# Will this change to a Trainium2 kernel pass its check?

The kernel runs 3 model parts in a row (beit, qwen317, starcoder3) on the 8 cores of one Trainium2 chip. It is written with Tile and Bass and kept as a source tree under src/, which a build step joins into one file. The check builds it, runs it in the instruction-level simulator with the race detector on, and compares the outputs with a reference. The source before the change passes.

## The change

~~~diff
--- /dev/null
+++ b/src/common/gains.py
@@ -0,0 +1,11 @@
+from src.common.types import AF, OP
+def merge(k, w, g, chunks, at, ready):
+    nc, s = k.nc, k.s
+    ready(nc.scalar)
+    ready(nc.vector)
+    for c in range(chunks):
+        b = c + chunks
+        nc.scalar.activation(w[:, b], w[:, b], AF.Copy, scale=g[:, b:b + 1]).then_inc(s.gw, 1)
+        nc.vector.wait_ge(s.gw, at + c + 1)
+        nc.vector.scalar_tensor_tensor(w[:, c], w[:, c], g[:, c:c + 1], w[:, b], op0=OP.mult, op1=OP.add).then_inc(s.gd, 1)
+
--- a/src/common/norm.py
+++ b/src/common/norm.py
@@ -60,15 +60,14 @@
 def rms_finish(k, at, x, g, d, eps, out):
     nc, s, n, q = k.nc, k.s, at.n, at.dve
     _, t, c = x.shape
-    many = out.shape[2] // c
-    xg = block(k.t.nx, t, many * c)
     across(k, n, q, t)
-    twice = x if many == 1 else x.unsqueeze(2).to_broadcast([128, t, many, c])
-    split = (lambda v: v) if many == 1 else (lambda v: v.rearrange("p t (m c) -> p t m c", m=many))
-    nc.vector.tensor_tensor(split(xg), twice, split(long(g, t)), op=OP.mult).then_inc(s.nd, 1)
+    if g is not None:
+        xg = block(k.t.nx, t, c)
+        nc.vector.tensor_tensor(xg, x, long(g, t), op=OP.mult).then_inc(s.nd, 1)
+        x, q = xg, q + 1
     rstd(k, at, n, t, d, eps)
     nc.vector.wait_ge(s.na, at.norm + 1)
-    nc.vector.wait_ge(s.nd, q + 1)
-    nc.vector.tensor_tensor(out, xg, wide(k.t.nrstd[:, :t], many * c), op=OP.mult).then_inc(s.nd, 1)
-    return at._replace(n=n + 1, norm=at.norm + 1, dve=q + 2)
+    nc.vector.wait_ge(s.nd, q)
+    nc.vector.tensor_tensor(out, x, wide(k.t.nrstd[:, :t], c), op=OP.mult).then_inc(s.nd, 1)
+    return at._replace(n=n + 1, norm=at.norm + 1, dve=q + 1)
 
--- a/src/common/sems.py
+++ b/src/common/sems.py
@@ -13,8 +13,8 @@
         bs=one("bs"), bm=one("bm"), br=one("br"), bx=one("bx"),
         sx=one("sx"), sr=one("sr"), sp=one("sp"),
         nd=one("nd"), na=one("na"),
-        ha=one("ha"), hm=one("hm"),
         rd=one("rd"), ra=one("ra"),
+        gw=one("gw"), gd=one("gd"),
         res=one("res"),
         end=many("end", 2),
         got=many("got", EXCHANGES), sent=many("sent", EXCHANGES),
--- a/src/common/types.py
+++ b/src/common/types.py
@@ -8,6 +8,4 @@
     soft: int = 0
     norm: int = 0
     dve: int = 0
-    hid: int = 0
-    xs: int = 0
 
--- a/src/qwen317/plan.py
+++ b/src/qwen317/plan.py
@@ -11,10 +11,11 @@
     *stack(arena.QWEN_W, 0, 4, ("qqkv_w", [128, 16, 512], BF), ("qo_w", [128, 2, 2048], BF)),
     *stack(arena.QWEN_W + 24_576, 0, 5, ("qgu_w", [128, 2, 16, 768], BF), ("qdown_w", [128, 6, 2048], BF)),
     *stack(A + 62_720, 0, 4, ("qcg", [128, 2, 3, 128], F32), ("qsg", [128, 2, 3, 128], F32), ("qcs", [128, 2, 2, 64], BF), ("qg", [128, 2, 128], BF)),
-    *stack(A + 42_752, 3, 5, ("qhall", [128, 256, 16], BF)),
+    *stack(A + 42_752, 3, 4, ("qz", [128, 256, 8], BF)),
+    *stack(A + 42_752, 5, 5, ("qhall", [128, 256, 16], BF)),
     *stack(A + 10_240, 4, 5, ("qgot", [128, 2, 2048], BF), ("qx", [128, 32, 16], F32)),
     *stack(A + 24_576, 4, 5, ("qpart", [128, 2, 2048], BF)),
-    *stack(A + 50_944, 3, 5, ("qhs", [128, 32, 16], BF)),
+    *stack(A + 50_944, 3, 5, ("qhs", [128, 32, 16], BF), ("qzs", [128, 32, 8], BF)),
     *stack(arena.BEIT_W, 4, 4, ("qn", [128, 2, 3, 128], F32), ("qsw", [128, 2, 3, 128], F32), ("qrot", [128, 2, 384], BF), ("qjunk", [128, 2, 3, 128], BF), ("qv", [128, 2, 3, 128], F32), ("qkt", [128, 3, 256], BF),
            ("qval", [128, 2, 128], BF), ("qp", [128, 4, 256], BF), ("qpts", [128, 2, 512], BF), ("qmix", [128, 2, 256], BF)),
     *stack(A, 5, 5, ("qact", [128, 2, 768], F32), ("qhr", [128, 2, 768], BF)),
--- a/src/qwen317/qkv.py
+++ b/src/qwen317/qkv.py
@@ -1,14 +1,13 @@
 from src.common.arena import narrow16, wide
 from src.common.evac import by_act
 from src.common.matmul import accumulate, flip
-from src.common.stream import landed
 from src.common.types import AF, OP
 def product(k, at, m, x):
     nc, s, t, w = k.nc, k.s, k.t, at.w
     nc.tensor.wait_ge(s.got[x], 16)
-    landed(k, nc.tensor, "qwq", "qwk", "qwv")
+    nc.tensor.wait_ge(s.gd, 8)
     nc.tensor.wait_ge(s.fw[w % 2], 2 * (w // 2))
-    accumulate(k, wide(k, w)[:, :512], lambda j: t.qhall[:, m * 128:m * 128 + 128, j], lambda j: t.qqkv_w[:, j, :], 16).then_inc(s.pw, 2)
+    accumulate(k, wide(k, w)[:, :512], lambda j: t.qz[:, m * 128:m * 128 + 128, j], lambda j: t.qqkv_w[:, j, :], 8).then_inc(s.pw, 2)
     nc.scalar.wait_ge(s.pw, 2 * w + 2)
     nc.scalar.copy(t.qn[:, m].rearrange("t h d -> t (h d)"), wide(k, w)[:, :384]).then_inc(s.ra, 1)
     nc.scalar.copy(t.qval[:, m, :], wide(k, w)[:, 384:512]).then_inc(s.fw[w % 2], 2)
--- a/src/qwen317/tokens.py
+++ b/src/qwen317/tokens.py
@@ -4,9 +4,9 @@
 from src.qwen317.plan import vec
 def arrive(k, at, x, y):
     nc, s, t = k.nc, k.s, k.t
-    at = norm.rms_finish(k, at, y, vec(k, "qwen317_g_a"), 1024, 0, t.qhs[:])
+    at = norm.rms_finish(k, at, y, None, 1024, 0, t.qzs[:])
     nc.gpsimd.wait_ge(s.nd, at.dve)
-    exchange.gather(k, x, spread(t.qhall[:]), t.qhs[:].rearrange("p (m t) c -> p m (t c)", t=16))
+    exchange.gather(k, x, spread(t.qz[:]), t.qzs[:].rearrange("p (m t) c -> p m (t c)", t=16))
     return at
 def keep(k, at, y):
     nc, s, t = k.nc, k.s, k.t
@@ -22,10 +22,9 @@
     nc.vector.tensor_tensor(t.qx[:, own, :], t.qx[:, own, :], sums, op=OP.add).then_inc(s.fn[n % 4], 1)
     nc.vector.wait_ge(s.fn[n % 4], n // 4 + 1)
     return norm.rms_sum(k, at._replace(n=n + 1), t.qx[:, own, :])
-def enter_finish(k, at, m, x, sent):
+def enter_finish(k, at, m, x):
     nc, s, t = k.nc, k.s, k.t
     own = slice(16 * m, 16 * m + 16)
-    nc.vector.wait_ge(s.sent[sent], 16)
     at = norm.rms_finish(k, at, t.qx[:, own, :], vec(k, "qwen317_g_m"), 2048, 0, t.qhs[:, own, :])
     nc.gpsimd.wait_ge(s.nd, at.dve)
     exchange.gather(k, x, spread(t.qhall[:])[:, m:m + 1], t.qhs[:, own, :].rearrange("p (m t) c -> p m (t c)", t=16))
--- a/src/schedule.py
+++ b/src/schedule.py
@@ -2,7 +2,9 @@
 from src.beit import attention as b_attn, mlp as b_mlp, plan as beit, qkv as b_qkv, residual as b_res
 from src.common import arena, consts, exchange, norm, sems, stream, vectors
 from src.common.evac import by_act, by_dve
+from src.common.gains import merge
 from src.common.rows import rows
+from src.common.stream import landed
 from src.common.types import At, BF, F32
 from src.common.warm import warm
 from src.qwen317 import attention as q_attn, mlp as q_mlp, plan as qwen, qkv as q_qkv, tables, tokens as q_tok
@@ -54,7 +56,7 @@
     stream.issue(k, beit.loads(k, 1))
     stream.issue(k, qwen.loads(k, 0))
     stream.issue(k, qwen.loads(k, 1, (s.got[7], 16)))
-    stream.issue(k, qwen.loads(k, 2, (s.got[12], 16)))
+    stream.issue(k, qwen.loads(k, 2))
 def section(k):
     nc, s, t = k.nc, k.s, k.t
     begin(k)
@@ -75,7 +77,6 @@
     at = b_mlp.enter_center(k, at, last)
     warm(k, at.n, 2)
     at = b_mlp.enter_finish(k, at, 3, last)
-    tables.build(k)
     at = b_mlp.enter_sum(k, at, (2,), rest)
     warm(k, at.n, 3)
     at = b_mlp.enter_center(k, at, rest)
@@ -92,6 +93,8 @@
         at = b_mlp.turn(k, at, i, made[m])
         at = b_mlp.down(k, at, m, i, n, i)
     b_mlp.send(k, 5, last, (at.w - 2, at.w - 1))
+    tables.build(k)
+    merge(k, t.qqkv_w, qwen.vec(k, "qwen317_g_a"), 8, 0, lambda eng: landed(k, eng, "qwq", "qwk", "qwv"))
     for m in (0, 1):
         made[m] = at.n
         at = b_mlp.up(k, at, m, 4)
@@ -145,13 +148,13 @@
         warm(k, at.n, 3)
         at = q_tok.enter_sum(k, at, m, 9 + m)
         warm(k, at.n, 2)
-        at = q_tok.enter_finish(k, at, m, 11 + m, 7)
+        at = q_tok.enter_finish(k, at, m, 11 + m)
     at = rows(k, at, t.by[:], t.brows[:], by_done, (by_act, by_act))
     y0_ends = (at.n - 2, at.n - 1)
     warm(k, at.n, 4)
     nc.gpsimd.wait_ge(s.got[12], 16)
     publish(k, 8, k.y[0], t.brows[:], y0_ends)
-    stream.issue(k, star.loads(k, 0, (beit_done, attention_done)))
+    stream.issue(k, star.loads(k, 0, (beit_done, attention_done, (s.got[12], 16))))
     made = []
     for m in range(2):
         at = q_mlp.up(k, at, m, 11 + m)
~~~

## Review

The change folds the qwen317_g_a gain into the weights and moves 8-chunk exchange tiles, waits and streaming. Nothing of src/ has been printed yet. What order of engine work does src/schedule.py set around tables.build and the stream issues?

~~~text
$ cat -n src/schedule.py | sed -n '1,80p'
1	from types import SimpleNamespace
2	from src.beit import attention as b_attn, mlp as b_mlp, plan as beit, qkv as b_qkv, residual as b_res
3	from src.common import arena, consts, exchange, norm, sems, stream, vectors
4	from src.common.evac import by_act, by_dve
5	from src.common.rows import rows
6	from src.common.types import At, BF, F32
7	from src.common.warm import warm
8	from src.qwen317 import attention as q_attn, mlp as q_mlp, plan as qwen, qkv as q_qkv, tables, tokens as q_tok
9	from src.starcoder3 import mlp as s_mlp, plan as star, tokens as s_tok
10	def run(tc, ins, outs):
11	    nc = tc.nc
12	    base = -(-nc.sbuf_base // 32) * 32
13	    with nc.sbuf_tensor("arena", [128, arena.SBUF // 2], BF), nc.psum_tensor("psum", [128, 4096], F32) as psum:
14	        t = arena.place(nc, base, consts.ROWS + beit.ROWS + qwen.ROWS + star.ROWS)
15	        k = SimpleNamespace(tc=tc, nc=nc, ins=ins, outs=outs, s=sems.take(tc), t=t, psum=psum, load={}, dmas=0)
16	        k.y = [nc.dram_tensor(f"y{i}", list(outs[i].shape), BF) for i in range(2)]
17	        tensors = lambda names: [getattr(t, n)[:] for n in names] + [psum[:, :]]
18	        done = {(k.s.end[0], 3): tensors(n for n in vars(t) if n not in star.LATE)}
19	        done |= {(k.s.got[x], 16): [y[:, :]] for x, y in zip((8, 17), k.y)}
20	        with tc.tile_critical(name="first", done=done):
21	            at = section(k)
22	            finish(k, 0, (nc.tensor, nc.scalar, nc.vector))
23	        for out, y in zip(outs, k.y):
24	            nc.sync.dma_start(out[:, :], y[:, :])
25	        done = {(k.s.end[1], 4): tensors(n for n in star.USED if n[:4] != "sout")}
26	        done |= {(k.s.got[24 + i], 16): [getattr(t, f"sout{i}")[:]] for i in range(6)}
27	        with tc.tile_critical(name="last", done=done):
28	            star_mlp(k, at)
29	            finish(k, 1, (nc.tensor, nc.scalar, nc.vector, nc.gpsimd))
30	        for m in range(2):
31	            for i in range(3):
32	                nc.sync.dma_start(outs[2][128 * m:128 * m + 128, 1024 * i:1024 * i + 1024], getattr(t, f"sout{3 * m + i}")[:])
33	def finish(k, i, engines):
34	    for eng in engines:
35	        eng.drain().then_inc(k.s.end[i], 1)
36	def begin(k):
37	    nc, s, t = k.nc, k.s, k.t
38	    stream.issue(k, beit.loads(k, 0))
39	    vectors.load(k, nc.scalar, s.vec, t.bvec, [f"beit_{n}" for n in beit.VECTORS[:2]])
40	    for i, n in enumerate("qkv"):
41	        nc.scalar.dma_start(t.bbias[:, i * 128:i * 128 + 128], k.ins[f"beit_b_{n}"][:].unsqueeze(0)).then_inc(s.vec, 16)
42	    norm.table(k)
43	    consts.build(k)
44	    nc.tensor.wait_ge(s.cp, 2)
45	    nc.tensor.wait_ge(s.cd, 6)
46	    warm(k, 0, 20)
47	    vectors.load(k, nc.gpsimd, s.vec2, t.bvec[:, 16:], [f"beit_{n}" for n in beit.VECTORS[2:]])
48	    nc.gpsimd.dma_start(t.brow[:], k.ins["beit_b_up"][:].unsqueeze(0)).then_inc(s.vec2, 16)
49	    vectors.load(k, nc.gpsimd, s.vec2, t.qvec, qwen.VECTORS)
50	    qwen.small(k, nc.gpsimd)
51	    for row, n in ((t.srow, "up"), (t.sbias, "down")):
52	        nc.gpsimd.dma_start(row[:], k.ins[f"starcoder3_b_{n}"][:].unsqueeze(0)).then_inc(s.vec2, 16)
53	    k.pid = nc.sync.partition_id()
54	    stream.issue(k, beit.loads(k, 1))
55	    stream.issue(k, qwen.loads(k, 0))
56	    stream.issue(k, qwen.loads(k, 1, (s.got[7], 16)))
57	    stream.issue(k, qwen.loads(k, 2, (s.got[12], 16)))
58	def section(k):
59	    nc, s, t = k.nc, k.s, k.t
60	    begin(k)
61	    at, turned = b_qkv.run(k, At())
62	    b_qkv.vectors(k)
63	    at = b_res.start(k, at)
64	    nc.gpsimd.wait_ge(s.pn, at.n)
65	    exchange.grant(k, 0)
66	    nc.gpsimd.wait_ge(s.credit[0], 16)
67	    b_attn.ready(k, turned)
68	    at = b_attn.run(k, at, (3, 4, 0, 1, 2), {3: (0, (3,)), 4: (1, (4,)), 2: (2, (0, 1, 2))})
69	    return beit_mlp(k, at)
70	def beit_mlp(k, at):
71	    nc, s, t = k.nc, k.s, k.t
72	    last, rest, made = (3, 4), (0, 1, 2), {}
73	    at = b_mlp.enter_sum(k, at, (0, 1), last)
74	    warm(k, at.n, 2)
75	    at = b_mlp.enter_center(k, at, last)
76	    warm(k, at.n, 2)
77	    at = b_mlp.enter_finish(k, at, 3, last)
78	    tables.build(k)
79	    at = b_mlp.enter_sum(k, at, (2,), rest)
80	    warm(k, at.n, 3)
~~~

Lines 1-80 show issue of qwen.loads parts 0 to 2 at lines 55-57, part 2 behind got[12], and tables.build at line 78. They do not show where merge's neighbours lie. What does beit_mlp run after line 80, and which exchanges and sends does the Qwen part use?

~~~text
$ cat -n src/schedule.py | sed -n '78,157p'
78	    tables.build(k)
79	    at = b_mlp.enter_sum(k, at, (2,), rest)
80	    warm(k, at.n, 3)
81	    at = b_mlp.enter_center(k, at, rest)
82	    nc.tensor.wait_ge(s.vec2, b_qkv.VEC2)
83	    made[3] = at.n
84	    at = b_mlp.up(k, at, 3, 3)
85	    at = b_mlp.enter_finish(k, at, 4, rest)
86	    b_mlp.activate(k, 0, made[3])
87	    made[4] = at.n
88	    at = b_mlp.up(k, at, 4, 3)
89	    b_mlp.activate(k, 1, made[4])
90	    for i, m in enumerate(last):
91	        n = at.n
92	        at = b_mlp.turn(k, at, i, made[m])
93	        at = b_mlp.down(k, at, m, i, n, i)
94	    b_mlp.send(k, 5, last, (at.w - 2, at.w - 1))
95	    for m in (0, 1):
96	        made[m] = at.n
97	        at = b_mlp.up(k, at, m, 4)
98	        b_mlp.activate(k, 2 + m, made[m])
99	    y = t.by[:, 48:, :]
100	    norm.table(k)
101	    at = b_mlp.leave(k, at, 5, last)
102	    at = norm.rms_sum(k, at, y)
103	    n = at.n
104	    at = b_mlp.turn(k, at, 2, made[0])
105	    at = b_mlp.down(k, at, 0, 2, n, 2)
106	    at = q_tok.arrive(k, at, 7, y)
107	    made[2] = at.n
108	    at = b_mlp.up(k, at, 2, 4)
109	    b_mlp.activate(k, 4, made[2])
110	    for i, m in ((3, 1), (4, 2)):
111	        n = at.n
112	        at = b_mlp.turn(k, at, i, made[m])
113	        at = b_mlp.down(k, at, m, i, n, 2)
114	    b_mlp.send(k, 6, rest, range(at.w - 3, at.w))
115	    exchange.grant(k, 1)
116	    warm(k, at.n, 8)
117	    return qwen_layer(k, at, y, (s.pw, 2 * at.w))
118	def publish(k, x, y, out, ends):
119	    for n in ends:
120	        k.nc.gpsimd.wait_ge(k.s.fn[n % 4], n // 4 + 1)
121	    exchange.gather_rows(k, x, y[:, :].rearrange("(m r p) f -> m r p f", p=16, r=8), out)
122	def qwen_layer(k, at, y, beit_done):
123	    nc, s, t = k.nc, k.s, k.t
124	    u = at.soft
125	    norm.table(k)
126	    for m in range(2):
127	        at = q_qkv.product(k, at, m, 7)
128	        at = q_qkv.rotate(k, at, m)
129	    nc.gpsimd.wait_ge(s.credit[1], 16)
130	    for m in range(2):
131	        n = at.n
132	        at = q_qkv.turn(k, at, m)
133	        at = q_attn.score(k, at, m, n)
134	    for m in range(2):
135	        at = q_attn.mix(k, at, m, u + 2 * m)
136	        if m == 0:
137	            for eng in (nc.scalar, nc.vector):
138	                eng.wait_ge(s.sent[6], 16)
139	        at = q_attn.project(k, at, m, at.n - 1, 9 + m)
140	    attention_done = (s.pw, 2 * at.w)
141	    at = q_tok.keep(k, at, y)
142	    at = b_mlp.leave(k, at, 6, (0, 1, 2))
143	    by_done = (s.nd, at.dve)
144	    for m in range(2):
145	        warm(k, at.n, 3)
146	        at = q_tok.enter_sum(k, at, m, 9 + m)
147	        warm(k, at.n, 2)
148	        at = q_tok.enter_finish(k, at, m, 11 + m, 7)
149	    at = rows(k, at, t.by[:], t.brows[:], by_done, (by_act, by_act))
150	    y0_ends = (at.n - 2, at.n - 1)
151	    warm(k, at.n, 4)
152	    nc.gpsimd.wait_ge(s.got[12], 16)
153	    publish(k, 8, k.y[0], t.brows[:], y0_ends)
154	    stream.issue(k, star.loads(k, 0, (beit_done, attention_done)))
155	    made = []
156	    for m in range(2):
157	        at = q_mlp.up(k, at, m, 11 + m)
~~~

The second half of the schedule shows arrive at line 106, product at line 127 and star.loads at line 154. The memory plan is wanted, because the diff moves the first phase of qhall and adds qz and qzs. What offsets, phases and loads does src/qwen317/plan.py give to the tiles?

~~~text
$ cat -n src/qwen317/plan.py | sed -n '1,75p'
1	from src.common import arena
2	from src.common.arena import stack
3	from src.common.stream import by_features, by_rows
4	from src.common.types import BF, F32
5	VECTORS = ("qwen317_g_a", "qwen317_g_m", "starcoder3_g_m", "starcoder3_b_m")
6	STARTS = (0, 16, 32, 56, 80)
7	A = arena.ACTS
8	ROWS = [
9	    *stack(4_096, 0, 9, ("qvec", [128, 80], BF), ("qvecf", [128, 80], F32), ("qms", [128, 2, 3], F32), ("qy", [128, 32, 16], BF)),
10	    *stack(A + 62_720, 5, 9, ("qrows", [32, 2048], BF)),
11	    *stack(arena.QWEN_W, 0, 4, ("qqkv_w", [128, 16, 512], BF), ("qo_w", [128, 2, 2048], BF)),
12	    *stack(arena.QWEN_W + 24_576, 0, 5, ("qgu_w", [128, 2, 16, 768], BF), ("qdown_w", [128, 6, 2048], BF)),
13	    *stack(A + 62_720, 0, 4, ("qcg", [128, 2, 3, 128], F32), ("qsg", [128, 2, 3, 128], F32), ("qcs", [128, 2, 2, 64], BF), ("qg", [128, 2, 128], BF)),
14	    *stack(A + 42_752, 3, 5, ("qhall", [128, 256, 16], BF)),
15	    *stack(A + 10_240, 4, 5, ("qgot", [128, 2, 2048], BF), ("qx", [128, 32, 16], F32)),
16	    *stack(A + 24_576, 4, 5, ("qpart", [128, 2, 2048], BF)),
17	    *stack(A + 50_944, 3, 5, ("qhs", [128, 32, 16], BF)),
18	    *stack(arena.BEIT_W, 4, 4, ("qn", [128, 2, 3, 128], F32), ("qsw", [128, 2, 3, 128], F32), ("qrot", [128, 2, 384], BF), ("qjunk", [128, 2, 3, 128], BF), ("qv", [128, 2, 3, 128], F32), ("qkt", [128, 3, 256], BF),
19	           ("qval", [128, 2, 128], BF), ("qp", [128, 4, 256], BF), ("qpts", [128, 2, 512], BF), ("qmix", [128, 2, 256], BF)),
20	    *stack(A, 5, 5, ("qact", [128, 2, 768], F32), ("qhr", [128, 2, 768], BF)),
21	    *stack(A + 20_480, 5, 5, ("qhidt", [128, 2, 768], BF)),
22	]
23	def loads(k, part, gate=None):
24	    ins, t = k.ins, k.t
25	    if part == 0:
26	        for n, a, b in (("q", 0, 256), ("k", 256, 384), ("v", 384, 512)):
27	            w = ins[f"qwen317_w_{n}"].rearrange("(h p j) n -> h p j n", p=128, j=8)
28	            yield f"qw{n}", [(t.qqkv_w[:, 8 * h:8 * h + 8, a:b], w[h]) for h in range(2)], gate
29	        yield "qo_w", by_rows(t.qo_w, ins["qwen317_w_o"], 1024), gate
30	    if part < 2:
31	        n = ("gate", "up")[part]
32	        yield f"qw{n}", [d for h in range(2) for d in by_features(t.qgu_w[:, part, 8 * h:8 * h + 8, :], ins[f"qwen317_w_{n}"], h)], gate
33	    else:
34	        yield "qdown", by_rows(t.qdown_w, ins["qwen317_w_down"], 1024), gate
35	def small(k, eng):
36	    ins, t, sem = k.ins, k.t, k.s.vec2
37	    for i, n in enumerate(("cos", "sin")):
38	        eng.dma_start(t.qcs[:, i], ins[f"qwen317_{n}"].rearrange("(m t) d -> t m d", t=128)).then_inc(sem, 16)
39	    for i, n in enumerate(("g_qn", "g_kn")):
40	        eng.dma_start(t.qg[:, i], ins[f"qwen317_{n}"][:].unsqueeze(0).to_broadcast([128, 128])).then_inc(sem, 16)
41	def vec(k, name):
42	    i = VECTORS.index(name)
43	    return k.t.qvecf[:, STARTS[i]:STARTS[i + 1]]
~~~

With the diff, those lines place qz at A+42752 and qzs after qhs. How do issue, landed and gates work in src/common/stream.py?

~~~text
$ cat -n src/common/stream.py | sed -n '1,60p'
1	from src.common.sems import LOADS
2	def issue(k, loads):
3	    nc, ring = k.nc, k.s.ld
4	    for name, dmas, gate in loads:
5	        if gate is not None:
6	            nc.sync.wait_ge(*gate)
7	        for dst, src in dmas:
8	            i = k.dmas
9	            if i >= LOADS:
10	                nc.sync.wait_ge(ring[i % LOADS], 16 * (i // LOADS))
11	            nc.sync.dma_start(dst, src).then_inc(ring[i % LOADS], 16)
12	            k.dmas = i + 1
13	        k.load[name] = (k.dmas - min(len(dmas), LOADS), k.dmas)
14	def landed(k, eng, *names):
15	    for name in names:
16	        for i in range(*k.load[name]):
17	            eng.wait_ge(k.s.ld[i % LOADS], 16 * (i // LOADS + 1))
18	def by_features(dst, w, h):
19	    rows = w.rearrange("(h p j) n -> h j p n", p=128, j=8)
20	    return [(dst[:, j, :], rows[h, j]) for j in range(8)]
21	def by_rows(dst, w, cols):
22	    rows = w.rearrange("(c p) n -> c p n", p=128)
23	    return [(dst[:, c, a:a + cols], rows[c, :, a:a + cols]) for c in range(rows.shape[0]) for a in range(0, w.shape[1], cols)]
~~~

In src/schedule.py the old tokens functions feed exchange 7 and exchanges 11 and 12. What do arrive, keep, enter_sum and enter_finish of src/qwen317/tokens.py read and write?

~~~text
$ cat -n src/qwen317/tokens.py | sed -n '1,50p'
1	from src.common import exchange, norm
2	from src.common.matmul import fold
3	from src.common.types import OP
4	from src.qwen317.plan import vec
5	def arrive(k, at, x, y):
6	    nc, s, t = k.nc, k.s, k.t
7	    at = norm.rms_finish(k, at, y, vec(k, "qwen317_g_a"), 1024, 0, t.qhs[:])
8	    nc.gpsimd.wait_ge(s.nd, at.dve)
9	    exchange.gather(k, x, spread(t.qhall[:]), t.qhs[:].rearrange("p (m t) c -> p m (t c)", t=16))
10	    return at
11	def keep(k, at, y):
12	    nc, s, t = k.nc, k.s, k.t
13	    nc.vector.tensor_copy(t.qx[:].rearrange("p t (h j) -> p t h j", h=2), y.unsqueeze(2).to_broadcast([128, 32, 2, 8])).then_inc(s.nd, 1)
14	    return at._replace(dve=at.dve + 1)
15	def enter_sum(k, at, m, x):
16	    nc, s, t, n = k.nc, k.s, k.t, at.n
17	    own = slice(16 * m, 16 * m + 16)
18	    nc.tensor.wait_ge(s.got[x], 16)
19	    sums = fold(k, n, [t.qgot[:, m, :]], 16)
20	    nc.vector.wait_ge(s.nd, at.dve)
21	    nc.vector.wait_ge(s.pn, n + 1)
22	    nc.vector.tensor_tensor(t.qx[:, own, :], t.qx[:, own, :], sums, op=OP.add).then_inc(s.fn[n % 4], 1)
23	    nc.vector.wait_ge(s.fn[n % 4], n // 4 + 1)
24	    return norm.rms_sum(k, at._replace(n=n + 1), t.qx[:, own, :])
25	def enter_finish(k, at, m, x, sent):
26	    nc, s, t = k.nc, k.s, k.t
27	    own = slice(16 * m, 16 * m + 16)
28	    nc.vector.wait_ge(s.sent[sent], 16)
29	    at = norm.rms_finish(k, at, t.qx[:, own, :], vec(k, "qwen317_g_m"), 2048, 0, t.qhs[:, own, :])
30	    nc.gpsimd.wait_ge(s.nd, at.dve)
31	    exchange.gather(k, x, spread(t.qhall[:])[:, m:m + 1], t.qhs[:, own, :].rearrange("p (m t) c -> p m (t c)", t=16))
32	    return at
33	def leave(k, at, m, x_in):
34	    nc, s, t, n = k.nc, k.s, k.t, at.n
35	    own = slice(16 * m, 16 * m + 16)
36	    nc.tensor.wait_ge(s.got[x_in], 16)
37	    sums = fold(k, n, [t.qgot[:, m, :]], 16)
38	    nc.vector.wait_ge(s.pn, n + 1)
39	    nc.vector.tensor_tensor(t.qy[:, own, :], t.qx[:, own, :], sums, op=OP.add).then_inc(s.fn[n % 4], 1)
40	    nc.vector.wait_ge(s.fn[n % 4], n // 4 + 1)
41	    return at._replace(n=n + 1)
42	def spread(hall):
43	    return hall.rearrange("p (m r t) c -> p m r (t c)", r=8, t=16)
~~~

Hazards: the merge reads of qvecf (line 43 of src/qwen317/plan.py), dropped sent[7], star gates, qzs neighbours, engines blocked on landing, rounding. What does tables.build wait for and signal?

~~~text
$ cat -n src/qwen317/tables.py | sed -n '1,40p'
1	from src.common.types import OP
2	from src.qwen317.config import SCALE
3	def build(k):
4	    nc, s, t = k.nc, k.s, k.t
5	    nc.vector.tensor_copy(t.qvecf[:], t.qvec[:])
6	    for m in range(2):
7	        for h in range(3):
8	            g = t.qg[:, h // 2]
9	            scale = SCALE if h < 2 else 1.0
10	            for a, sign in ((0, -scale), (64, scale)):
11	                here, there = slice(a, a + 64), slice(64 - a, 128 - a)
12	                nc.vector.scalar_tensor_tensor(t.qcg[:, m, h, here], t.qcs[:, 0, m], scale, g[:, here], op0=OP.mult, op1=OP.mult)
13	                last = nc.vector.scalar_tensor_tensor(t.qsg[:, m, h, here], t.qcs[:, 1, m], sign, g[:, there], op0=OP.mult, op1=OP.mult)
14	    last.then_inc(s.cd, 1)
~~~

tables.build holds no wait; its nc.vector copy into qvecf at line 5 carries no increment, and line 14 alone adds one to cd. In the change, merge's nc.scalar activation reads qvecf through g directly afterwards. What do turn, down, send and activate of src/beit/mlp.py put on nc.scalar and nc.vector before merge?

~~~text
$ cat -n src/beit/mlp.py | sed -n '1,75p'
1	from src.beit import residual
2	from src.beit.plan import vec
3	from src.common import exchange, norm
4	from src.common.arena import narrow, narrow16, wide
5	from src.common.evac import by_act, by_dve
6	from src.common.matmul import accumulate, flip, fold
7	from src.common.stream import landed
8	from src.common.types import AF
9	def own(k, tiles):
10	    return slice(16 * tiles[0], 16 * tiles[-1] + 16)
11	def enter_sum(k, at, x_in, tiles):
12	    nc, t, n, o = k.nc, k.t, at.n, own(k, tiles)
13	    for x in x_in:
14	        nc.tensor.wait_ge(k.s.got[x], 16)
15	    sums = fold(k, n, [t.bgot[:, m, :] for m in tiles], 8)
16	    at = residual.add(k, at._replace(n=n + 1), n, sums, "ls_a", o.start, o.stop, t.bxt[:, o, :])
17	    return norm.ln_sum(k, at, t.bxt[:, o, :])
18	def enter_center(k, at, tiles):
19	    return norm.ln_center(k, at, k.t.bxt[:, own(k, tiles), :], 1024)
20	def enter_finish(k, at, x, tiles):
21	    nc, s, t, o = k.nc, k.s, k.t, own(k, tiles)
22	    at = norm.ln_finish(k, at, vec(k, "g_m"), vec(k, "b_m"), 1024, 0, t.bhs[:, o, :])
23	    nc.gpsimd.wait_ge(s.nd, at.dve)
24	    exchange.gather(k, x, t.bhall[:, 8 * o.start:8 * o.stop, :].rearrange("p (m r t) c -> p m r (t c)", r=8, t=16),
25	                    t.bhs[:, o, :].rearrange("p (m t) c -> p m (t c)", t=16))
26	    return residual.add_bias(k, at, o.start, o.stop)
27	def up(k, at, m, x):
28	    nc, s, t, n = k.nc, k.s, k.t, at.n
29	    nc.tensor.wait_ge(s.got[x], 16)
30	    landed(k, nc.tensor, "bup_w")
31	    nc.tensor.wait_ge(s.fn[n % 4], n // 4)
32	    accumulate(k, narrow(k, n), lambda j: t.bhall[:, m * 128:m * 128 + 128, j], lambda j: t.bup_w[:, j, :], 8, t.brow[:]).then_inc(s.pn, 1)
33	    return at._replace(n=n + 1)
34	def activate(k, i, n):
35	    nc, s = k.nc, k.s
36	    nc.scalar.wait_ge(s.pn, n + 1)
37	    nc.scalar.activation(k.t.bhr[:, i % 2, :], narrow(k, n), AF.Gelu_apprx_tanh).then_inc(s.fn[n % 4], 1)
38	def turn(k, at, i, made):
39	    n = at.n
40	    k.nc.tensor.wait_ge(k.s.fn[made % 4], made // 4 + 1)
41	    flip(k, n, k.t.bhr[:, i % 2, :], 4)
42	    by_dve(k, k.t.bhidt[:, i % 2, :], narrow16(k, n)[:, :512], (k.s.pn, n + 1), k.s.fn[n % 4])
43	    return at._replace(n=n + 1)
44	def down(k, at, m, i, turned, sent):
45	    nc, s, t, w = k.nc, k.s, k.t, at.w
46	    landed(k, nc.tensor, "bdown_w")
47	    nc.tensor.wait_ge(s.fn[turned % 4], turned // 4 + 1)
48	    nc.tensor.wait_ge(s.fw[w % 2], 2 * (w // 2))
49	    for h in range(2):
50	        cols = slice(h * 512, h * 512 + 512)
51	        accumulate(k, wide(k, w)[:, cols], lambda c: t.bhidt[:, i % 2, c * 128:c * 128 + 128], lambda c: t.bdown_w[:, c, cols], 4).then_inc(s.pw, 1)
52	        (nc.scalar if h else nc.vector).wait_ge(s.sent[sent], 16)
53	        (by_act if h else by_dve)(k, t.bpart[:, m, cols], wide(k, w)[:, cols], (s.pw, 2 * w + 1 + h), s.fw[w % 2])
54	    return at._replace(w=w + 1)
55	def send(k, x, tiles, ends):
56	    nc, s, t = k.nc, k.s, k.t
57	    for w in ends:
58	        nc.gpsimd.wait_ge(s.fw[w % 2], 2 * (w // 2) + 2)
59	    a, b = tiles[0], tiles[-1] + 1
60	    exchange.scatter(k, x, t.bgot[:, a:b, :], t.bpart[:, a:b, :])
61	def leave(k, at, x_in, tiles):
62	    t, n, o = k.t, at.n, own(k, tiles)
63	    k.nc.tensor.wait_ge(k.s.got[x_in], 16)
64	    sums = fold(k, n, [t.bgot[:, m, :] for m in tiles], 8)
65	    return residual.add(k, at._replace(n=n + 1), n, sums, "ls_m", o.start, o.stop, t.by[:, o, :])
~~~

Lines 61-62 of src/schedule.py call run and vectors of src/beit/qkv.py. What cd counts do they reach, and does nc.scalar wait there on a later cd?

~~~text
$ cat -n src/beit/qkv.py | sed -n '1,70p'
1	from src.beit import ln
2	from src.beit.plan import vec
3	from src.beit.config import SCALE
4	from src.common.arena import narrow, narrow16
5	from src.common.matmul import accumulate, flip
6	from src.common.stream import landed
7	from src.common.types import AF, OP
8	from src.common.warm import warm
9	VEC, VEC2 = 16 * 5, 16 * 17
10	ORDER = "S0 S1 X0 T0 X1 T1 B0 S2 X2 W0 Q0 T2 S3 X3 W1 Q1 F0 T3 S4 X4 W2 Q2 F1 T4 W3 Q3 F2 W4 Q4 F3 F4".split()
11	def run(k, at):
12	    nc, s, t = k.nc, k.s, k.t
13	    groups = [g for g in ORDER if g[0] in "BTQF"]
14	    slot = {(g[0], int(g[1])): at.n + i for i, g in enumerate(groups)}
15	    nc.vector.wait_ge(s.vec, VEC)
16	    nc.vector.tensor_copy(t.bvecf[:, :16], t.bvec[:, :16]).then_inc(s.cd, 1)
17	    for g in ORDER:
18	        kind, m = g[0], int(g[1])
19	        if kind == "S":
20	            ln.stats(k, m)
21	        elif kind == "X":
22	            ln.scale(k, m, slot)
23	        elif kind == "W":
24	            done = sum(x[0] in "BTQF" for x in ORDER[:ORDER.index(g)])
25	            warm(k, at.n + done, 2)
26	        elif kind == "T":
27	            ln.turn(k, m, slot["T", m])
28	        elif kind == "B":
29	            fold_norm(k, slot["B", 0])
30	        elif kind == "Q":
31	            product(k, m, slot["Q", m], slot["T", m], slot["B", 0])
32	        else:
33	            turn_heads(k, m, slot["F", m], slot["Q", m])
34	    return at._replace(n=at.n + len(groups)), [slot["F", m] for m in range(5)]
35	def vectors(k):
36	    nc, s, t = k.nc, k.s, k.t
37	    nc.vector.wait_ge(s.vec2, VEC2)
38	    nc.vector.tensor_copy(t.bvecf[:, 16:], t.bvec[:, 16:]).then_inc(s.cd, 1)
39	    nc.vector.wait_ge(s.cd, 10)
40	    nc.vector.tensor_tensor(t.lsbo[:], vec(k, "ls_a"), vec(k, "b_o"), op=OP.mult).then_inc(s.cd, 1)
41	    nc.vector.tensor_tensor(t.lsbd[:], vec(k, "ls_m"), vec(k, "b_down"), op=OP.mult).then_inc(s.cd, 1)
42	def fold_norm(k, n):
43	    nc, s, t = k.nc, k.s, k.t
44	    nc.tensor.wait_ge(s.vec, VEC)
45	    landed(k, nc.tensor, "bwq", "bwk", "bwv")
46	    nc.tensor.wait_ge(s.fn[n % 4], n // 4)
47	    bias = vec(k, "b_a", f32=False)
48	    bank = narrow(k, n)[:, :384]
49	    accumulate(k, bank, lambda j: bias[:, j:j + 1].to_broadcast([128, 128]), lambda j: t.bqkv_w[:, :, j, :], 8, t.bbias[:]).then_inc(s.pn, 1)
50	    nc.vector.wait_ge(s.pn, n + 1)
51	    nc.vector.tensor_copy(t.bbiasf[:], bank).then_inc(s.fn[n % 4], 1)
52	    for eng, half in ((nc.vector, range(5)), (nc.scalar, range(5, 8))):
53	        eng.wait_ge(s.pn, n + 1)
54	        eng.wait_ge(s.cd, 7)
55	        for j in half:
56	            w, g = t.bqkv_w[:, :, j, :], vec(k, "g_a")[:, j:j + 1]
57	            last = nc.vector.tensor_scalar(w, w, g, None, op0=OP.mult) if eng is nc.vector else nc.scalar.activation(w, w, AF.Copy, scale=g)
58	        last.then_inc(s.cd, 1)
59	def product(k, m, n, turned, bias):
60	    nc, s, t = k.nc, k.s, k.t
61	    nc.tensor.wait_ge(s.fn[n % 4], n // 4)
62	    nc.tensor.wait_ge(s.fn[turned % 4], turned // 4 + 1)
63	    nc.tensor.wait_ge(s.cd, 9)
64	    bank = narrow(k, n)[:, :384]
65	    accumulate(k, bank, lambda j: t.bh0[:, j, m * 128:m * 128 + 128], lambda j: t.bqkv_w[:, :, j, :], 8).then_inc(s.pn, 1)
66	    nc.vector.wait_ge(s.pn, n + 1)
67	    nc.vector.wait_ge(s.fn[bias % 4], bias // 4 + 1)
68	    nc.vector.tensor_tensor(t.bqkv[:, m, :], bank, t.bbiasf[:], op=OP.add).then_inc(s.fn[n % 4], 1)
69	def turn_heads(k, m, n, made):
70	    nc, s, t = k.nc, k.s, k.t
~~~

The star loads are called at line 154 of src/schedule.py with a tuple the change makes longer, and star tiles may take over Qwen memory. What do the rows and loads of src/starcoder3/plan.py say?

~~~text
$ cat -n src/starcoder3/plan.py | sed -n '1,60p'
1	from src.common import arena
2	from src.common.arena import stack
3	from src.common.stream import by_features, by_rows
4	from src.common.types import BF, F32
5	A, Q = arena.ACTS, arena.QWEN_W
6	ROWS = [
7	    *stack(14_848, 0, 9, ("srow", [1, 768], BF)),
8	    *stack(6_144, 0, 9, ("sbias", [1, 3072], BF)),
9	    *stack(arena.BEIT_W, 5, 7, ("sup0_w", [128, 16, 768], BF)),
10	    *stack(Q, 5, 7, ("sup1_w", [128, 8, 768], BF), ("sdown0_w", [128, 2, 3072], BF)),
11	    *stack(Q + 24_576, 6, 7, ("shall", [128, 256, 24], BF), ("sdown1_w", [128, 4, 3072], BF), ("sgot", [128, 2, 3072], BF)),
12	    *stack(A + 33_280, 6, 7, ("sx", [128, 32, 24], F32), ("shs", [128, 32, 24], BF), ("shr", [128, 2, 768], BF)),
13	    *stack(A, 7, 7, ("spart", [128, 2, 3072], BF), ("shidt", [128, 2, 768], BF)),
14	    *stack(A + 18_432, 7, 7, ("srows", [16, 6, 1024], BF)),
15	    *stack(A + 42_752, 7, 7, *((f"sout{i}", [128, 1024], BF) for i in range(6))),
16	]
17	LATE = ("sgot", "spart", "shidt", "srows", "shr", *(f"sout{i}" for i in range(6)))
18	USED = (*LATE, "srow", "sbias", "shall", "sup0_w", "sup1_w", "sdown0_w", "sdown1_w", "ident", "sel", "one", "qrows")
19	def loads(k, part, gates):
20	    up, t = k.ins["starcoder3_w_up"], k.t
21	    for gate in gates:
22	        k.nc.sync.wait_ge(*gate)
23	    if part == 0:
24	        yield "sup", [d for h in range(3) for d in by_features(t.sup0_w[:, 8 * h:8 * h + 8, :] if h < 2 else t.sup1_w, up, h)], None
25	        yield "sdown0", by_rows(t.sdown0_w, k.ins["starcoder3_w_down"][:256, :], 1024), None
26	    else:
27	        yield "sdown1", by_rows(t.sdown1_w, k.ins["starcoder3_w_down"][256:, :], 1024), None
28	def up_weight(k, j, cols):
29	    return k.t.sup0_w[:, j, cols] if j < 16 else k.t.sup1_w[:, j - 16, cols]
30	def down_weight(k, c, cols):
31	    return k.t.sdown0_w[:, c, cols] if c < 2 else k.t.sdown1_w[:, c - 2, cols]
~~~

The gates of the sync queue are open as a hazard, since line 54 of src/schedule.py issues beit.loads(k, 1) before Qwen part 0. What offsets, phases and load gates does src/beit/plan.py give?

~~~text
$ cat -n src/beit/plan.py | sed -n '1,70p'
1	from concourse import bass
2	from src.common import arena
3	from src.common.arena import stack
4	from src.common.stream import by_features, by_rows
5	from src.common.types import BF, F32
6	VECTORS = ("g_a", "b_a", "b_o", "ls_a", "g_m", "b_m", "b_down", "ls_m")
7	ROWS = [
8	    *stack(1_920, 0, 9, ("bvec", [128, 64], BF), ("bvecf", [128, 64], F32), ("lsbo", [128, 8], F32), ("lsbd", [128, 8], F32),
9	           ("mx", [128, 4], F32), ("rs", [128, 4], F32), ("nsum", [128, 48], F32), ("nrstd", [128, 48], F32),
10	           ("bst", [128, 2, 2, 6], F32), ("bmv", [128, 5, 2], F32), ("brs", [128, 5], F32), ("brow", [1, 512], BF)),
11	    *stack(arena.BEIT_W, 0, 3, ("bqkv_w", [128, 3, 8, 128], BF), ("bo_w", [128, 1024], BF), ("bup_w", [128, 8, 512], BF), ("bdown_w", [128, 4, 1024], BF)),
12	    *stack(arena.ACTS, 0, 0, ("bx", [128, 5, 1024], BF), ("bh0", [128, 8, 640], BF), ("bxn", [128, 2, 1024], BF)),
13	    *stack(arena.ACTS, 1, 4, ("bgot", [128, 5, 1024], BF)),
14	    *stack(arena.ACTS + 10_240, 1, 3, ("bhall", [128, 640, 8], BF)),
15	    *stack(arena.ACTS + 20_480, 1, 1, ("bpts", [128, 2, 640], BF), ("bmix", [128, 128], BF)),
16	    *stack(arena.ACTS + 24_576, 0, 3, ("bpart", [128, 5, 1024], BF)),
17	    *stack(arena.ACTS + 34_816, 0, 4, ("bxt", [128, 80, 8], F32), ("bhs", [128, 80, 8], BF)),
18	    *stack(arena.ACTS + 38_656, 0, 1, ("bqkv", [128, 5, 384], BF), ("bqkt", [128, 3, 640], BF), ("bpos", [128, 2, 1152], BF), ("bp", [128, 2, 2, 640], BF)),
19	    *stack(arena.ACTS + 38_656, 2, 3, ("bhr", [128, 2, 512], BF), ("bhidt", [128, 2, 512], BF)),
20	    *stack(arena.ACTS + 56_064, 0, 0, ("bxr", [80, 1024], BF), ("bbias", [1, 384], BF)),
21	    *stack(12_288, 0, 0, ("bbiasf", [128, 384], F32)),
22	    *stack(arena.ACTS + 56_064, 1, 6, ("nx", [128, 512], F32), ("nsq", [128, 512], F32)),
23	    *stack(16_384, 3, 4, ("by", [128, 80, 8], BF)),
24	    *stack(arena.ACTS + 60_160, 3, 4, ("brows", [80, 1024], BF)),
25	]
26	def loads(k, part):
27	    ins, t = k.ins, k.t
28	    x = lambda m: (f"bx{m}", [(t.bx[:, m, :], ins["beit_x"][m * 128:m * 128 + 128, :])], None)
29	    if part == 0:
30	        yield x(0)
31	        yield x(1)
32	        for i, n in enumerate("qkv"):
33	            yield f"bw{n}", [(t.bqkv_w[:, i], ins[f"beit_w_{n}"].rearrange("(p j) n -> p j n", j=8))], None
34	        for m in range(2, 5):
35	            yield x(m)
36	        return
37	    yield "bxr", [(t.bxr[16 * m:16 * m + 16, :], ins["beit_x"][bass.ds(k.pid * 16 + m * 128, 16), :]) for m in range(5)], None
38	    rows = [ins["beit_pos_bias"][e:e + 1, 0:1152] for e in range(2)]
39	    yield "bpos", [(t.bpos[:, e, :], bass.AP(row.tensor, row.offset, [[1, 128], [1, 1152]])) for e, row in enumerate(rows)], None
40	    yield "bo_w", [(t.bo_w[:], ins["beit_w_o"][:, :])], None
41	    yield "bup_w", by_features(t.bup_w, ins["beit_w_up"], 0), None
42	    yield "bdown_w", by_rows(t.bdown_w, ins["beit_w_down"], 1024), None
43	def vec(k, name, f32=True):
44	    i = VECTORS.index(name)
45	    return (k.t.bvecf if f32 else k.t.bvec)[:, 8 * i:8 * i + 8]
~~~

The printed gates close two items: star.loads waits every gate at lines 21-22 of src/starcoder3/plan.py, and beit and Qwen part 0 carry none. In turn, down, send and activate of src/beit/mlp.py nc.scalar passes only pn, pw and sent waits. Where in all of src/ is cd waited or incremented?

~~~text
$ grep -rnE 's\.cd\b' src
src/qwen317/tables.py:14:    last.then_inc(s.cd, 1)
src/qwen317/qkv.py:28:    nc.vector.wait_ge(s.cd, 13)
src/schedule.py:45:    nc.tensor.wait_ge(s.cd, 6)
src/common/consts.py:21:    nc.vector.memset(t.zeros[:], 0.0).then_inc(s.cd, 1)
src/common/consts.py:22:    nc.vector.memset(t.ones[:], 1.0).then_inc(s.cd, 1)
src/common/consts.py:23:    nc.vector.memset(t.one[:], 1.0).then_inc(s.cd, 1)
src/common/consts.py:24:    nc.vector.memset(t.eps[:, 0:1], 1e-6).then_inc(s.cd, 1)
src/common/consts.py:25:    nc.vector.memset(t.eps[:, 1:2], 1e-5).then_inc(s.cd, 1)
src/common/consts.py:28:        nc.vector.tensor_reduce(t.sel[:], t.ident[:].rearrange("k (r p) -> k p r", p=16), axis=AX.X, op=OP.add).then_inc(s.cd, 1)
src/beit/ln.py:13:    nc.scalar.wait_ge(s.cd, 6)
src/beit/qkv.py:16:    nc.vector.tensor_copy(t.bvecf[:, :16], t.bvec[:, :16]).then_inc(s.cd, 1)
src/beit/qkv.py:38:    nc.vector.tensor_copy(t.bvecf[:, 16:], t.bvec[:, 16:]).then_inc(s.cd, 1)
src/beit/qkv.py:39:    nc.vector.wait_ge(s.cd, 10)
src/beit/qkv.py:40:    nc.vector.tensor_tensor(t.lsbo[:], vec(k, "ls_a"), vec(k, "b_o"), op=OP.mult).then_inc(s.cd, 1)
src/beit/qkv.py:41:    nc.vector.tensor_tensor(t.lsbd[:], vec(k, "ls_m"), vec(k, "b_down"), op=OP.mult).then_inc(s.cd, 1)
src/beit/qkv.py:54:        eng.wait_ge(s.cd, 7)
src/beit/qkv.py:58:        last.then_inc(s.cd, 1)
src/beit/qkv.py:63:    nc.tensor.wait_ge(s.cd, 9)
src/beit/residual.py:17:        nc.vector.wait_ge(s.cd, 11)
~~~

The cd grep shows nc.scalar waits only for 6 and 7, against the final 13. Nothing orders the read of qvecf in merge.

## Verdict

1. The change folds qwen317_g_a into qqkv_w in merge, on nc.scalar and nc.vector, right after tables.build, and gathers rows without that gain into qz.
2. The hazard that weighs most is qvecf. nc.vector writes it (tables.py line 5, no increment); tables.py line 14 adds the last cd increment. Before, rms_finish read it on nc.vector. Now merge's nc.scalar activation reads it as scale after landed alone, which waits ring ld (stream.py lines 14-17). The cd grep shows nc.scalar waits only for 6 and 7, against the final 13. Earlier down and by_act wait on sent and pw, both for work ahead of the copy. Nothing orders the read: it fires. fold_norm waits cd 7 for the same kind of read (beit/qkv.py line 54).
3. Dropped sent[7]: qzs is separate from qhs (A+51968 against A+50944), and rms_finish writes qhs. Later sout bytes cover qzs; that order was not fully traced, so it stays open at low weight.
4. Star gates: src/starcoder3/plan.py lines 21-22 wait every gate, so got[12] still holds. Closed.
5. Deadlock: Qwen part 0 and the beit loads carry no gate, so landed cannot hang on later work. Closed.
6. Chunk pairing b = c + 8 fits keep's h, j layout; rounding stays open at low weight.

Forecast: data race.

## The check

~~~text
tile_stack_beit_qwen317_starcoder3.py: 33 modules, 1235 lines
E   concourse.bass_interp.WorkerRaceCondition: Worker process crashed during simulation: 1 (exit code 1), 2 (exit code 1), 3 (exit code 1), 4 (exit code 1), 5 (exit code 1), 6 (exit code 1), 7 (exit code 1), 8 (exit code 1)
E   Worker 1 raised bass_rust.RaceCondition: Single-core race (core 0)
E   READ(timed_kernel/qvecf_142) without proper synchronization with prior op WRITE(timed_kernel/qvecf_142) which is DVE instruction #105, but this READ is only synchronized with DVE instructions through #103.
E   Prior Instruction I-1347 : DVE TensorCopy out=[dt.float32@timed_kernel/qvecf_142_set:[[80, 128], [1, 80]]] in=[dt.bfloat16@timed_kernel/qvec_141_set:[[80, 128], [1, 80]]]  layer=timed_kernel
E   Current Instruction I-1384 : ACT Activation wait:S[ld3]>=64 out=[dt.bfloat16@timed_kernel/qqkv_w_146_set+4096:[[8192, 128], [1, 512]]] in=[dt.bfloat16@timed_kernel/qqkv_w_146_set+4096:[[8192, 128], [1, 512]], 0, dt.float32@timed_kernel/qvecf_142_set+8:[[80, 128], [1, 1]], 0] func=ActivationFunctionType.Copy  update:S[gw]++1 layer=timed_kernel
E   Prior WRITE AP: PhysicalAccessPattern(ap=[[80, 128], [1, 80]], offset=0, dtype=dt.float32, dynamic_ap_info=None, memref='timed_kernel/qvecf_142', memsetref='timed_kernel/qvecf_142_set', shape_register=None, bass_ap=None)
E   Current READ AP: PhysicalAccessPattern(ap=[[80, 128], [1, 1]], offset=8, dtype=dt.float32, dynamic_ap_info=None, memref='timed_kernel/qvecf_142', memsetref='timed_kernel/qvecf_142_set', shape_register=None, bass_ap=None)
E   Shadow view of prior WRITE:671
E   Shadow view of current READ:696
E   Prior Instruction Traceback:
E     File "test_sim_stack_beit_qwen317_starcoder3.py", line 1161, in test_tile_stack_beit_qwen317_starcoder3
E       _rtest()
E     File "test_sim_stack_beit_qwen317_starcoder3.py", line 867, in test_tile_stack_beit_qwen317_starcoder3
E       _ret = tile_stack_beit_qwen317_starcoder3_kernel(tc, ins, outs)
E     File "src/main.py:14, in tile_stack_beit_qwen317_starcoder3_kernel
E       schedule__run(tc, ins, outs)
E     File "src/schedule.py:23, in schedule__run
E       at = schedule__section(k)
E     File "src/schedule.py:71, in schedule__section
E       return schedule__beit_mlp(k, at)
E     File "src/schedule.py:96, in schedule__beit_mlp
E       qwen317_tables__build(k)
E     File "src/qwen317/tables.py:5, in qwen317_tables__build
E       nc.vector.tensor_copy(t.qvecf[:], t.qvec[:])
E   Current Instruction Traceback:
E     File "test_sim_stack_beit_qwen317_starcoder3.py", line 1161, in test_tile_stack_beit_qwen317_starcoder3
E       _rtest()
E     File "test_sim_stack_beit_qwen317_starcoder3.py", line 867, in test_tile_stack_beit_qwen317_starcoder3
E       _ret = tile_stack_beit_qwen317_starcoder3_kernel(tc, ins, outs)
E     File "src/main.py:14, in tile_stack_beit_qwen317_starcoder3_kernel
E       schedule__run(tc, ins, outs)
E     File "src/schedule.py:23, in schedule__run
E       at = schedule__section(k)
E     File "src/schedule.py:71, in schedule__section
E       return schedule__beit_mlp(k, at)
E     File "src/schedule.py:97, in schedule__beit_mlp
E       common_gains__merge(k, t.qqkv_w, qwen317_plan__vec(k, "qwen317_g_a"), 8, 0, lambda eng: common_stream__landed(k, eng, "qwq", "qwk", "qwv"))
E     File "src/common/gains.py:8, in common_gains__merge
E       nc.scalar.activation(w[:, b], w[:, b], common_types__AF.Copy, scale=g[:, b:b + 1]).then_inc(s.gw, 1)
E   caused by RuntimeError: in instruction I-1384: OpDebugInfo(OpDebugInfoData { op_name: None, tensorizer_id: None, filename: Some("tile_stack_beit_qwen317_starcoder3.py"), lineno: Some(29), bass_funcname: Some("common_gains__merge"), kernel_name: Some("test_tile_stack_beit_qwen317_starcoder3:timed_kernel"), 
E   (The other workers' errors are in this exception's `raised`, and on stderr.)
1 failed
~~~

## Finding the cause

The detector names the ACT read of qvecf in src/common/gains.py line 8 against the DVE copy in src/qwen317/tables.py line 5. Does one nc.scalar wait on cd, set between tables.build and merge, let the changed kernel pass?

The message names a READ of qvecf by ACT instruction I-1384, the first activation of merge (src/common/gains.py line 8), unsynchronized with DVE instruction 105, the TensorCopy of src/qwen317/tables.py line 5; ACT is synchronized with DVE through 103. The read waits for the ld ring, ld3 on the instruction itself, since ready is landed. src/schedule.py lines 96-97 of the change put tables.build and merge side by side, and merge is the first nc.scalar reader of this gain. The copy is covered by the cd increment of src/qwen317/tables.py line 14, which brings cd to 13: six in consts, one bvecf copy, two in fold_norm, three in vectors, one here. nc.scalar has no wait for it. The vector reads follow gw, hence follow the same wait.

~~~diff
--- a/src/schedule.py
+++ b/src/schedule.py
@@ -94,6 +94,7 @@
         at = b_mlp.down(k, at, m, i, n, i)
     b_mlp.send(k, 5, last, (at.w - 2, at.w - 1))
     tables.build(k)
+    nc.scalar.wait_ge(s.cd, 13)
     merge(k, t.qqkv_w, qwen.vec(k, "qwen317_g_a"), 8, 0, lambda eng: landed(k, eng, "qwq", "qwk", "qwv"))
     for m in (0, 1):
         made[m] = at.n
~~~

The check likely passes: nc.scalar reads qvecf after cd 13, nc.vector reads it after gw, and the tables stand ahead of merge on nc.vector, so the new wait should not block. A rounding difference in the merged weights is the remaining risk.

~~~text
tile_stack_beit_qwen317_starcoder3.py: 33 modules, 1236 lines
Relative error of output 0 in the simulator: 3.371e-03
Relative error of output 1 in the simulator: 4.900e-03
Relative error of output 2 in the simulator: 5.469e-03
1 passed
~~~

## Why

In the changed kernel, tables.build copies qvec into qvecf on nc.vector (src/qwen317/tables.py line 5), and the only increment in that function is the cd increment on its last operation, line 14. merge follows at once; before its nc.scalar activation reads qvecf as scale, it puts only the landed waits on nc.scalar, on the ld ring of the weight loads. The run on the change raised RaceCondition: the ACT read was synchronized with DVE only through instruction 103, while the copy is 105. Adding just nc.scalar.wait_ge(s.cd, 13) between the two calls made the check pass.

In these runs, an nc.scalar read of a gain copied by nc.vector failed with no wait covering the copy, and held behind such a cd wait, as fold_norm has with cd 7 for bvecf.

Read before the verdict: src/schedule.py:1-80, src/schedule.py:78-157, src/qwen317/plan.py:1-75, src/common/stream.py:1-60, src/qwen317/tokens.py:1-50, src/qwen317/tables.py:1-40, src/beit/mlp.py:1-75, src/beit/qkv.py:1-70, src/starcoder3/plan.py:1-60, src/beit/plan.py:1-70.
